# Will this change to a Trainium2 kernel pass its check?

The kernel runs 3 model parts in a row (aimv2, helium, llama1b) on the 8 cores of one Trainium2 chip. It is written with Tile and Bass and kept as a source tree under src/, which a build step joins into one file. The check builds it, runs it in the instruction-level simulator with the race detector on, and compares the outputs with a reference. The source before the change passes.

## The change

~~~diff
--- a/src/common/arena.py
+++ b/src/common/arena.py
@@ -20,12 +20,12 @@
     rows=(0, 1, 2, 3), q=4, k=5, v=6, table=7,
     scores=(0, 1, 2, 3), weights=(4, 7), mix=(5, 6), project=(7, 1, 2, 3),
     gate=(4, 4, 6, 4), up=(5, 5, 7, 5), hidden=(0, 1), down=((6, 7), (2, 3), (2, 3), (2, 3)),
-    fold=(2, 6, 2, 2), out=(2, 3, 0, 3),
+    fold=(2, 6, 2, 0), out=(2, 3, 0, 3),
 )
 HELIUM = SimpleNamespace(
     norm=(1, 0), raw=(6, 6, 4), swapped=(7, 7, 5), scores=((6, 7), (6, 7), (4, 5)), weights=(0, 1), project=(2, 6, 7),
 )
-LLAMA1B = SimpleNamespace(chain=3, qkv=2, past=2, values=2, keys=(4, 5))
+LLAMA1B = SimpleNamespace(chain=3, qkv=2, past=2, values=2, keys=(2, 3, 4, 5))
 class Arena:
     def __init__(self, nc, stack):
         self.nc = nc
--- a/src/helium/loads.py
+++ b/src/helium/loads.py
@@ -8,11 +8,13 @@
         src = k.ins[f"helium_w_{name}"][first : first + 1024, :].rearrange("(k p) c -> p k c", p=P)
         loads.append((w, w[:, :, c : c + n], src))
     return loads
-def load_angles(k, b, after):
+def load_angles(k, b):
     loads = [(raw, raw[:], k.ins[name][:, :].rearrange("(t p) c -> p t c", p=P)) for raw, name in ((b.cosn, "helium_cos"), (b.sinn, "helium_sin"))]
-    k.stream.load("load_angles", loads, after=after)
+    k.stream.load("load_angles", loads)
 def load_front(k, b, after):
-    k.stream.load("load_helium", rows(k, b, 0) + rows(k, b, 1), after=after)
+    low, high = rows(k, b, 0), rows(k, b, 1)
+    k.stream.load("load_helium", low[:1] + high, after=after)
+    k.stream.load("load_helium_kv", low[1:], queue="scalar", after=after)
 def load_back(k, b, after):
     src = k.ins["helium_w_o"][:, :].rearrange("(k p) c -> p k c", p=P)
     k.stream.load("load_helium_o", pieces(b.wo, b.wo[:], src, 8), after=after)
--- a/src/llama1b/cache.py
+++ b/src/llama1b/cache.py
@@ -19,5 +19,5 @@
     lane.over(bank, c.keysT)
 def steps(k, c):
     act, dve = (k.act, k.nc.scalar.copy), (k.dve, k.nc.vector.tensor_copy)
-    return [(turn, c, 2 * i, BANKS[i % 2], *(act, dve)[i % 2]) for i in range(4)]
+    return [(turn, c, 2 * i, BANKS[i], *(act, dve)[i % 2]) for i in range(4)]
 
--- a/src/llama1b/plan.py
+++ b/src/llama1b/plan.py
@@ -16,16 +16,14 @@
     "xs": ([P, 2, SEQS], BF16),
     "ownT": ([SEQS, QUARTERS, P], BF16),
     "mixq": ([P, QUARTERS, HEAD], BF16),
+    "trigr": ([SEQS, 2, 2, 32], F32),
 }
-FRONT = {
+TURN_A = {"turnA": ([SEQS, HEADS + 1, HEAD], F32), "vnew": ([SEQS, HEAD], BF16)}
+TURN_B = {"turnB": ([SEQS, HEADS + 1, HEAD], F32), "knew": ([P, SEQS], BF16)}
+TURNED = {"turned": ([SEQS, HEADS + 1, HEAD], BF16)}
+SPREAD = {
+    "spread": ([P, PAIRS * (ROWS + 8)], BF16),
     "trig": ([SEQS, 2, 2, 32], F32),
-    "trigr": ([SEQS, 2, 2, 32], F32),
-    "turnA": ([SEQS, HEADS + 1, HEAD], F32),
-    "turnB": ([SEQS, HEADS + 1, HEAD], F32),
-    "turned": ([SEQS, HEADS + 1, HEAD], BF16),
-    "spread": ([P, PAIRS * (ROWS + 8)], BF16),
-    "knew": ([P, SEQS], BF16),
-    "vnew": ([SEQS, HEAD], BF16),
 }
 TAIL = {
     "sq": ([P, KT, SEQS], BF16),
@@ -47,9 +45,12 @@
         self.at = {}
         self.lay(CACHE, arena.ENTRY, arena.ENTRY_END)
         self.lay(FRONT_A, arena.TWIN2, arena.TWIN2_END)
-        self.lay(FRONT_B, arena.WEIGHTS1, arena.WEIGHTS1 + 6 * arena.K)
+        self.lay(SPREAD, self.lay(FRONT_B, arena.WEIGHTS1, arena.WEIGHTS1 + 4 * arena.K), arena.WEIGHTS1 + 6 * arena.K)
         self.lay(BACK, arena.RECEIVE, arena.RECEIVE + 8 * arena.K)
         self.lay(EARLY, work_at, arena.WORK2_END)
-        self.lay(FRONT, arena.HIDDEN1, arena.HIDDEN1_END)
+        rows = arena.HIDDEN1
+        self.lay(TURN_A, rows, rows + 1408)
+        self.lay(TURN_B, rows + 2 * 1408, rows + 3 * 1408)
+        self.lay(TURNED, rows + 4 * 1408, rows + 4 * 1408 + 704)
         self.lay(TAIL, self.receive(RECEIVE, receive_at, arena.RECEIVE_END), arena.SLAB)
 
--- a/src/llama1b/scores.py
+++ b/src/llama1b/scores.py
@@ -42,7 +42,7 @@
         nc.tensor.matmul(new[0:ROWS, 0:SEQS], c.spread[:, j * ROWS : (j + 1) * ROWS], c.knew[:], start=j == 0, stop=False)
     c.at["scored new"] = pe.add(nc.tensor.matmul(new[0:ROWS, 0:SEQS], ident[0:ROWS, 0:ROWS], k.consts.own_key[:], start=False, stop=True))
     pe.over(c.spread, c.knew, c.keysT, past, new)
-def weights(k, c):
+def exponents(k, c):
     nc, act, dve = k.nc, k.act, k.dve
     past, new = k.bank[PASTS], k.bank[NEW]
     dve.wait(c.at["scored"])
@@ -54,9 +54,11 @@
     act.wait(n)
     act.add(softmax.exponents(nc, c.weights[:, 0:PAST], past[0:ROWS, :], c.nmax[:, 2:3], c.rsum[:, 0:1]))
     n = act.add(softmax.exponents(nc, c.weights[:, PAST:], new[0:ROWS, 0:SEQS], c.nmax[:, 2:3], c.rsum[:, 1:2]))
-    k.give(n, PASTS, NEW)
+    c.at["powered"] = k.give(n, PASTS, NEW)
     act.over(past, new, c.nmax)
-    dve.wait(n)
+def divide(k, c):
+    nc, dve = k.nc, k.dve
+    dve.wait(c.at["powered"])
     n = dve.add(nc.vector.tensor_tensor(c.rsum[:, 2:3], c.rsum[:, 0:1], c.rsum[:, 1:2], ALU.add))
     dve.wait(n)
     c.at["weighed"] = softmax.divide(k, c.weights[:], c.rsum[:, 2:3], c.rinv[:])
--- a/src/schedule.py
+++ b/src/schedule.py
@@ -45,11 +45,11 @@
     return [
         (a_loads.load_entry, a),
         (consts.first,), CUT,
-        (a_loads.load_index,), (a_loads.load_mlp, a),
+        (a_loads.load_index,), (a_loads.load_mlp, a), (h_loads.load_angles, b),
         (warm, 7, 4), (turn, a, 0), (copy, a, 0, dve), (squares, a, 0), (warm, 7, 3), CUT,
         (gains.turn, 7, 1), CUT,
         (turn, a, 1), (copy, a, 1, dve), (squares, a, 1), (turn, a, 2), (copy, a, 2, dve), (squares, a, 2),
-        (turn, a, 3), (copy, a, 3, dve), (squares, a, 3), (warm, 7, 1), (a_norm.roots, a),
+        (turn, a, 3), (copy, a, 3, dve), (squares, a, 3), (warm, 7, 1), (a_norm.roots, a), (l_loads.load_cache, c, "k", [0], []),
         (a_loads.load_own, a),
         (consts.rest,), (h_weights.constants, b), CUT,
     ]
@@ -74,7 +74,7 @@
         (project, a, 1), (send_x1, a, 1), gain(dve, a.wg, range(3)), (mix, a, 0),
         (project, a, 2), (send_x1, a, 2), (send_mix, a, 0), gain(dve, a.wg, range(3, 8)), gain(act, a.wu, range(2)),
         (project, a, 3), (send_x1, a, 3), gain(dve, a.wu, range(4, 8)), gain(act, a.wu, range(2, 4)), (warm, 4, 6),
-        (sq, a, 1, dve), (h_loads.load_angles, b, [a.x1R[1]]), (h_loads.load_front, b, [a.x1R[1]]),
+        (sq, a, 1, dve), (h_loads.load_front, b, [a.x1R[1]]),
         (up, a, 1, 0), (sums, a, 1), (roots, a, 1), (up, a, 1, 1), (activate, a, 1),
         (up, a, 2, 0), (sq, a, 2, dve), (turn, a, 1), (h_weights.twice, b), (sums, a, 2), (roots, a, 2), (warm, 2, 1),
         (down, a, 1, dve, act), (send_down, a, 1),
@@ -91,26 +91,28 @@
     swap, values, table, rotate, own = h_qkv.swap, h_qkv.values, h_norm.table, h_qkv.rotate, h_project.own_columns
     mix = lambda t: [(h_att.mix, b, t, 0), (h_att.mix, b, t, 1), (h_att.send, b, t)]
     return [
-        (sq, a, b, 0, act), (h_loads.load_back, b, [a.zR[0]]), (l_loads.load_queries, c, [a.zR[0]]), (l_loads.load_cache, c, "k", [0], [a.zR[0]]),
+        (sq, a, b, 0, act), (h_loads.load_back, b, [a.zR[0]]), (l_loads.load_queries, c, [a.zR[0]]),
         (products, a, b, 0, 0), (sums, b, 0), (roots, b, 0), (products, a, b, 0, 1), (rounded, b, 0), (values, b, 0), (swap, b, 0), (table, b, 0),
         (turn, a, 3), (rotate, b, 0), (own, a, b, 0), (warm, 4, 3),
         (scores, b, 0, 0), (scores, b, 0, 1), (fold, a, 2), (send_z, a, 2), (warm, 4, 3), (divide, b, 0, 0), (weights, b, 0, 0, dve), (warm, 4, 1),
         (divide, b, 0, 1), (weights, b, 0, 1, dve), (warm, 4, 1), *mix(0),
-        (down, a, 3, dve, act), (send_down, a, 3), (a_up.squares, a, 0, act), (up, a, 0, 0), (a_up.sums, a, 0), (a_up.roots, a, 0), (a_fold.rows, a, 1),
+        (down, a, 3, dve, act), (send_down, a, 3), (a_up.squares, a, 0, act), (up, a, 0, 0), (a_fold.rows, a, 1),
         (sq, a, b, 1, dve), (products, a, b, 1, 0), (sums, b, 1), (roots, b, 1), (products, a, b, 1, 1), (rounded, b, 1), (values, b, 1),
+        (a_up.sums, a, 0), (a_up.roots, a, 0),
         (h_project.run, b, 0), (l_loads.load_front, c, [b.mixR[0]]), (l_loads.load_cache, c, "k", [1], [b.mixR[0]]),
-        (swap, b, 1), (l_enter.pick, b, c), (l_enter.send, c), (table, b, 1), (rotate, b, 1), (own, a, b, 1), (fold, a, 3), (send_z, a, 3),
-        (up, a, 0, 1), (a_up.activate, a, 0), keys[0], (scores, b, 1, 0), (scores, b, 1, 1), (a_fold.rows, a, 2), (a_fold.rows, a, 3),
-        (turn, a, 0), (divide, b, 1, 0), (divide, b, 1, 1), keys[1], (warm, 3, 2),
+        (swap, b, 1), (l_enter.pick, b, c), (l_enter.send, c), (table, b, 1), (rotate, b, 1), (own, a, b, 1),
+        (scores, b, 1, 0), (scores, b, 1, 1), keys[0], (fold, a, 3), (send_z, a, 3), keys[1], (up, a, 0, 1), (a_fold.rows, a, 2),
         (l_enter.gain, c), (l_loads.load_cache, c, "v", [0, 1], [c.xR]), (l_loads.load_back, c, [c.xR]),
-        (l_qkv.products, c, 0), (l_enter.sums, c), (l_enter.roots, c), (l_qkv.tables, c), (l_qkv.scale_tables, c), (l_qkv.products, c, 1),
-        (l_qkv.rotate, c), (weights, b, 1, 0, act), (weights, b, 1, 1, act), keys[2], keys[3], *mix(1), (outputs.send_first, a, b), (outputs.store_first, a, b),
-        (l_scores.spread, c), (warm, 2, 2), (l_scores.scores, c), (sq, a, b, 2, dve), (l_scores.weights, c),
-        (products, a, b, 2, 0), (sums, b, 2), (products, a, b, 2, 1), (rounded, b, 2), (l_mix.turn, c), (roots, b, 2), (values, b, 2), (swap, b, 2),
-        (l_mix.values, c), (table, b, 2), (rotate, b, 2), (own, a, b, 2), (warm, 6, 1), (l_mix.lift, c), (l_mix.send, c),
+        (divide, b, 1, 0), (divide, b, 1, 1), (l_qkv.products, c, 0), (l_enter.sums, c), (l_enter.roots, c), (a_up.activate, a, 0),
+        (l_qkv.tables, c), (l_qkv.scale_tables, c), (l_qkv.products, c, 1),
+        (l_qkv.rotate, c), (weights, b, 1, 0, act), (weights, b, 1, 1, act), keys[2], keys[3],
+        (l_scores.spread, c), *mix(1), (outputs.send_first, a, b), (turn, a, 0), (a_fold.rows, a, 3), (l_scores.scores, c), (sq, a, b, 2, dve),
+        (l_scores.exponents, c), (products, a, b, 2, 0), (sums, b, 2), (roots, b, 2), (products, a, b, 2, 1), (l_scores.divide, c), (rounded, b, 2),
+        (l_mix.turn, c), (table, b, 2), (swap, b, 2), (values, b, 2),
+        (l_mix.values, c), (rotate, b, 2), (own, a, b, 2), (warm, 6, 2), (l_mix.lift, c), (l_mix.send, c),
         (scores, b, 2, 0), (scores, b, 2, 1), (down, a, 0, dve, act), (send_down, a, 0), (divide, b, 2, 0), (divide, b, 2, 1),
-        (weights, b, 2, 0, dve), (weights, b, 2, 1, act), *mix(2), (l_project.run, b, c), (h_project.run, b, 1), (fold, a, 0), (a_fold.rows, a, 0),
-        (warm, 3, 6), (h_project.run, b, 2),
+        (weights, b, 2, 0, dve), (weights, b, 2, 1, act), *mix(2), (outputs.store_first, a, b), (l_project.run, b, c), (h_project.run, b, 1), (fold, a, 0),
+        (a_fold.rows, a, 0), (warm, 3, 2), (h_project.run, b, 2),
         (outputs.send_last, a, b, c), (outputs.store_last, a, b, c),
     ]
 
~~~

## Review

The diff moves outputs.store_first, a_fold.rows, the fold of tile 3 and the K-cache load in src/schedule.py, and changes AIMV2.fold and LLAMA1B.keys in src/common/arena.py. What order do the calls of the enter list and the aimv2 list stand in before the change, and under which names are the functions that move imported?

~~~text
$ cat -n src/schedule.py | sed -n '1,80p'
1	from contextlib import ExitStack
2	from src import outputs
3	from src.aimv2 import attention as a_att
4	from src.aimv2 import fold as a_fold
5	from src.aimv2 import loads as a_loads
6	from src.aimv2 import mlp_down as a_down
7	from src.aimv2 import mlp_up as a_up
8	from src.aimv2 import norm as a_norm
9	from src.aimv2 import plan as a_plan
10	from src.aimv2 import project as a_project
11	from src.aimv2 import qkv as a_qkv
12	from src.common import arena, consts, exchange, gains
13	from src.common.core import Core
14	from src.common.play import CUT, play
15	from src.common.warm import warm
16	from src.helium import attention as h_att
17	from src.helium import loads as h_loads
18	from src.helium import norm as h_norm
19	from src.helium import plan as h_plan
20	from src.helium import project as h_project
21	from src.helium import qkv as h_qkv
22	from src.helium import weights as h_weights
23	from src.llama1b import cache as l_cache
24	from src.llama1b import enter as l_enter
25	from src.llama1b import loads as l_loads
26	from src.llama1b import mix as l_mix
27	from src.llama1b import plan as l_plan
28	from src.llama1b import project as l_project
29	from src.llama1b import qkv as l_qkv
30	from src.llama1b import scores as l_scores
31	def run(tc, ins, outs):
32	    with ExitStack() as stack:
33	        k = Core(tc, ins, outs, stack)
34	        a = a_plan.Plan(k.arena)
35	        b = h_plan.Plan(k.arena, a.receive_end)
36	        c = l_plan.Plan(k.arena, b.work_end, b.receive_end)
37	        k.gains = gains.Gains(k.arena, k.consts.end, arena.CONSTS_END)
38	        with exchange.opened(tc, a.received + b.received + c.received, 32) as k.exchange, tc.manual_schedule():
39	            play(k, "enter", enter(k, a, b, c))
40	            play(k, "aimv2", aimv2(k, a, b, c))
41	            play(k, "helium", helium(k, a, b, c))
42	def enter(k, a, b, c):
43	    dve = k.dve
44	    turn, copy, squares = a_norm.turn, a_norm.copy, a_norm.squares
45	    return [
46	        (a_loads.load_entry, a),
47	        (consts.first,), CUT,
48	        (a_loads.load_index,), (a_loads.load_mlp, a),
49	        (warm, 7, 4), (turn, a, 0), (copy, a, 0, dve), (squares, a, 0), (warm, 7, 3), CUT,
50	        (gains.turn, 7, 1), CUT,
51	        (turn, a, 1), (copy, a, 1, dve), (squares, a, 1), (turn, a, 2), (copy, a, 2, dve), (squares, a, 2),
52	        (turn, a, 3), (copy, a, 3, dve), (squares, a, 3), (warm, 7, 1), (a_norm.roots, a),
53	        (a_loads.load_own, a),
54	        (consts.rest,), (h_weights.constants, b), CUT,
55	    ]
56	def aimv2(k, a, b, c):
57	    act, dve = k.act, k.dve
58	    scores, exponents, weights, copy, mix, send_mix = a_att.scores, a_att.exponents, a_att.weights, a_att.copy, a_att.mix, a_att.send
59	    project, send_x1 = a_project.run, a_project.send
60	    gain = lambda lane, w, tiles: (a_up.gains, a, lane, w, tiles)
61	    scale = lambda lane, half, tiles: (h_weights.scale, b, lane, half, tiles)
62	    sq, up, sums, roots = a_up.squares, a_up.products, a_up.sums, a_up.roots
63	    activate, turn, down, send_down = a_up.activate, a_up.turn, a_down.run, a_down.send
64	    queries, keys, values = a_qkv.copy_queries, a_qkv.copy_keys, a_qkv.copy_values
65	    return [
66	        (a_qkv.gains_qk, a), (a_qkv.gains_v, a), (a_norm.diagonals, a), (a_qkv.products_qk, a),
67	        (a_qkv.products_v, a, range(6)), (queries, a, 1, 1), (keys, a), (queries, a, 2, 2),
68	        (scores, a, 1), (a_qkv.products_v, a, (6, 7)), (scores, a, 2), (scores, a, 3), (exponents, a, 1), (values, a),
69	        (queries, a, 0, 1), (scores, a, 0), (exponents, a, 2),
70	        (warm, 4, 2), (weights, a, 1), (exponents, a, 3), (warm, 5, 2), (copy, a, 1, dve), (mix, a, 1), (send_mix, a, 1),
71	        (weights, a, 2), (warm, 6, 1), (copy, a, 2, act), (exponents, a, 0), (mix, a, 2), (send_mix, a, 2),
72	        (weights, a, 3), (warm, 5, 2), (copy, a, 3, dve), (mix, a, 3), (send_mix, a, 3),
73	        (gains.turn, 4, 2), (weights, a, 0), (warm, 6, 1), (copy, a, 0, act), (warm, 4, 3),
74	        (project, a, 1), (send_x1, a, 1), gain(dve, a.wg, range(3)), (mix, a, 0),
75	        (project, a, 2), (send_x1, a, 2), (send_mix, a, 0), gain(dve, a.wg, range(3, 8)), gain(act, a.wu, range(2)),
76	        (project, a, 3), (send_x1, a, 3), gain(dve, a.wu, range(4, 8)), gain(act, a.wu, range(2, 4)), (warm, 4, 6),
77	        (sq, a, 1, dve), (h_loads.load_angles, b, [a.x1R[1]]), (h_loads.load_front, b, [a.x1R[1]]),
78	        (up, a, 1, 0), (sums, a, 1), (roots, a, 1), (up, a, 1, 1), (activate, a, 1),
79	        (up, a, 2, 0), (sq, a, 2, dve), (turn, a, 1), (h_weights.twice, b), (sums, a, 2), (roots, a, 2), (warm, 2, 1),
80	        (down, a, 1, dve, act), (send_down, a, 1),
~~~

Those lines gave the imports, the enter list and the aimv2 list up to line 80; the helium list is in the diff itself. Hazards so far: tiles relaid at WEIGHTS1, HIDDEN1 and in EARLY, four key banks, fold bank 0. How does src/common/arena.py, touched by the diff, place the regions and banks?

~~~text
$ cat -n src/common/arena.py | sed -n '1,80p'
1	from types import SimpleNamespace
2	from src.common.types import BF16, F32, P
3	SLAB = 207 * 1024
4	BANKS = 8
5	K = 1024
6	ENTRY, ENTRY_KEYS, ENTRY_END = 0, 16 * K, 24 * K
7	WEIGHTS1, WEIGHTS1_END = 24 * K, 49 * K
8	WORK1, WORK1_END = 49 * K, 88 * K
9	SOFTMAX1 = WORK1
10	HEADS1 = WORK1 + 8 * K
11	HIDDEN1, HIDDEN1_END = WORK1 + 12 * K, WORK1 + 12 * K + 7040
12	DOWN1 = WORK1_END - 11 * K
13	WEIGHTS2, WEIGHTS2_END = 88 * K, 112 * K
14	TWIN2, TWIN2_END = WEIGHTS2 + 8 * K, WEIGHTS2 + 16 * K
15	WORK2, WORK2_END = 112 * K, 132 * K
16	CONSTS, CONSTS_END = 132 * K, 136 * K
17	RECEIVE, RECEIVE_END = 136 * K, 206 * K
18	assert RECEIVE_END <= SLAB
19	AIMV2 = SimpleNamespace(
20	    rows=(0, 1, 2, 3), q=4, k=5, v=6, table=7,
21	    scores=(0, 1, 2, 3), weights=(4, 7), mix=(5, 6), project=(7, 1, 2, 3),
22	    gate=(4, 4, 6, 4), up=(5, 5, 7, 5), hidden=(0, 1), down=((6, 7), (2, 3), (2, 3), (2, 3)),
23	    fold=(2, 6, 2, 2), out=(2, 3, 0, 3),
24	)
25	HELIUM = SimpleNamespace(
26	    norm=(1, 0), raw=(6, 6, 4), swapped=(7, 7, 5), scores=((6, 7), (6, 7), (4, 5)), weights=(0, 1), project=(2, 6, 7),
27	)
28	LLAMA1B = SimpleNamespace(chain=3, qkv=2, past=2, values=2, keys=(4, 5))
29	class Arena:
30	    def __init__(self, nc, stack):
31	        self.nc = nc
32	        self.slab = stack.enter_context(nc.sbuf_tensor("slab", [P, SLAB // 2], BF16))
33	        self.base = nc.sbuf_base - SLAB
34	        self.bank = [stack.enter_context(nc.psum_tensor(f"bank{i}", [P, 512], F32)) for i in range(BANKS)]
35	        self.used = {}
36	    def place(self, name, shape, dtype, at, end=SLAB):
37	        size = 2 if dtype == BF16 else 4
38	        for n in shape[1:]:
39	            size *= n
40	        assert at % 64 == 0 and at + size <= end, (name, at, size, end)
41	        tensor = self.nc.alloc_sbuf_tensor_at(name, list(shape), dtype, offset=self.base + at)
42	        self.used[name] = (at, at + size)
43	        return tensor, -(-(at + size) // 64) * 64
44	    def lay(self, places, at, end, prefix=""):
45	        out = {}
46	        for name, (shape, dtype) in places.items():
47	            out[name], at = self.place(prefix + name, shape, dtype, at, end)
48	        return out, at
49	def wide(bank):
50	    return bank.bitcast(BF16)
~~~

The arena gave HIDDEN1 at 61 K, ending 7040 bytes later; WEIGHTS1 24 K to 49 K; banks are fixed and place checks the 64-byte alignment and the end. Which tiles in src/llama1b/plan.py, the file of the diff's tables, lie where?

~~~text
$ cat -n src/llama1b/plan.py | sed -n '1,70p'
1	from src.common import arena
2	from src.common.places import Places, per
3	from src.common.types import BF16, CORES, F32, P
4	from src.llama1b.config import HEAD, HEADS, KT, OUT, PAIRS, PAST, QUARTERS, ROWS, SEQS, TILES
5	CACHE = {
6	    **per(2, "kc", [P, SEQS // 2, TILES, HEAD], BF16),
7	    "vc": ([P, SEQS, TILES, HEAD], BF16),
8	    "keysT": ([P, PAIRS, PAST], BF16),
9	}
10	FRONT_A = {"wq": ([P, KT, HEADS * HEAD], BF16)}
11	FRONT_B = {"wkv": ([P, CORES, 2, 2, HEAD], BF16)}
12	BACK = {"wo": ([P, KT, OUT], BF16)}
13	EARLY = {
14	    "cosn": ([SEQS, 32], BF16),
15	    "sinn": ([SEQS, 32], BF16),
16	    "xs": ([P, 2, SEQS], BF16),
17	    "ownT": ([SEQS, QUARTERS, P], BF16),
18	    "mixq": ([P, QUARTERS, HEAD], BF16),
19	}
20	FRONT = {
21	    "trig": ([SEQS, 2, 2, 32], F32),
22	    "trigr": ([SEQS, 2, 2, 32], F32),
23	    "turnA": ([SEQS, HEADS + 1, HEAD], F32),
24	    "turnB": ([SEQS, HEADS + 1, HEAD], F32),
25	    "turned": ([SEQS, HEADS + 1, HEAD], BF16),
26	    "spread": ([P, PAIRS * (ROWS + 8)], BF16),
27	    "knew": ([P, SEQS], BF16),
28	    "vnew": ([SEQS, HEAD], BF16),
29	}
30	TAIL = {
31	    "sq": ([P, KT, SEQS], BF16),
32	    "xg": ([P, KT, SEQS], BF16),
33	    "weights": ([ROWS, PAST + SEQS], BF16),
34	    "weightsT": ([P, TILES, ROWS], BF16),
35	    "mixs": ([P, 2, SEQS], BF16),
36	    "ys": ([SEQS, OUT], BF16),
37	    "mean": ([SEQS, 1], F32),
38	    "r": ([SEQS, 1], F32),
39	    "nmax": ([ROWS, 3], F32),
40	    "rsum": ([ROWS, 3], F32),
41	    "rinv": ([ROWS, 1], F32),
42	}
43	RECEIVE = {"xR": ([P, CORES, 2, SEQS], BF16), "mixR": ([P, CORES, 2, SEQS], BF16), "yN": ([SEQS, CORES, OUT], BF16)}
44	class Plan(Places):
45	    def __init__(self, arena_, work_at, receive_at):
46	        super().__init__(arena_, "l_")
47	        self.at = {}
48	        self.lay(CACHE, arena.ENTRY, arena.ENTRY_END)
49	        self.lay(FRONT_A, arena.TWIN2, arena.TWIN2_END)
50	        self.lay(FRONT_B, arena.WEIGHTS1, arena.WEIGHTS1 + 6 * arena.K)
51	        self.lay(BACK, arena.RECEIVE, arena.RECEIVE + 8 * arena.K)
52	        self.lay(EARLY, work_at, arena.WORK2_END)
53	        self.lay(FRONT, arena.HIDDEN1, arena.HIDDEN1_END)
54	        self.lay(TAIL, self.receive(RECEIVE, receive_at, arena.RECEIVE_END), arena.SLAB)
~~~

The llama plan showed kc0 first in ENTRY at offset 0, and turnA, turnB and turned formerly in a row at HIDDEN1. The diff leaves 1408 bytes between their bounds there and loads kc0 in enter. Which tiles does the aimv2 plan lay, and with what shapes?

~~~text
$ grep -rnE 'self\.lay\(|self\.place\(|per\(|": \(\[|arena\.(ENTRY|HIDDEN1|WEIGHTS1|TWIN2|WORK)|^(HEAD|HEADS|KT|PAIRS|PAST|ROWS|SEQS|TILES|OUT|QUARTERS)\b' src/aimv2
src/aimv2/config.py:2:TILES = TOKENS // 128
src/aimv2/config.py:4:KT = WIDTH // 128
src/aimv2/plan.py:6:    **per(TILES, "x", [P, KT * P], BF16),
src/aimv2/plan.py:7:    **per(2, "junk", [P, KT * P], BF16),
src/aimv2/plan.py:8:    "diag": ([P, 2, TILES, P], BF16),
src/aimv2/plan.py:9:    "table": ([P, TOKENS], F32),
src/aimv2/plan.py:11:TURNED = {"hT": ([P, KT, TOKENS], BF16)}
src/aimv2/plan.py:12:SQUARES = per(TILES, "sq", [P, KT, P], BF16)
src/aimv2/plan.py:14:    **per(PARTS, "w1", [P, 2, STEP, P], BF16),
src/aimv2/plan.py:15:    "w1v": ([P, KT, P], BF16),
src/aimv2/plan.py:16:    "wo": ([P, KT, P], BF16),
src/aimv2/plan.py:17:    "wg": ([P, KT, HIDDEN], BF16),
src/aimv2/plan.py:18:    "wu": ([P, KT, HIDDEN], BF16),
src/aimv2/plan.py:19:    "wd": ([P, 3, KT * P], BF16),
src/aimv2/plan.py:21:SOFTMAX = {**per(TILES, "P", [P, TOKENS], BF16), **per(TILES, "PT", [P, TILES, P], BF16)}
src/aimv2/plan.py:22:HEADS = {
src/aimv2/plan.py:23:    "qT": ([P, TOKENS], BF16),
src/aimv2/plan.py:24:    "kT": ([P, TOKENS], BF16),
src/aimv2/plan.py:25:    "v": ([P, TILES, P], BF16),
src/aimv2/plan.py:27:ROWS = {
src/aimv2/plan.py:28:    **per(2, "tanh", [P, HIDDEN], F32),
src/aimv2/plan.py:29:    **per(2, "gate", [P, HIDDEN], F32),
src/aimv2/plan.py:30:    **per(2, "hid", [P, HIDDEN], BF16),
src/aimv2/plan.py:33:    "xs": ([P, TILES, P], BF16),
src/aimv2/plan.py:34:    **per(TILES, "mixs", [P, P], BF16),
src/aimv2/plan.py:35:    **per(TILES, "x1f", [P, P], F32),
src/aimv2/plan.py:36:    **per(TILES, "x1s", [P, P], BF16),
src/aimv2/plan.py:37:    **per(TILES, "ys", [P, P], BF16),
src/aimv2/plan.py:38:    **per(TILES, "yn", [P, P], BF16),
src/aimv2/plan.py:39:    "ssq": ([P, TILES], F32),
src/aimv2/plan.py:40:    "r": ([P, TILES], F32),
src/aimv2/plan.py:41:    "high": ([P, TILES], BF16),
src/aimv2/plan.py:42:    "low": ([P, TILES], F32),
src/aimv2/plan.py:43:    **per(TILES, "nmax", [P, 1], F32),
src/aimv2/plan.py:44:    **per(TILES, "rsum", [P, 1], F32),
src/aimv2/plan.py:45:    **per(TILES, "rinv", [P, 1], F32),
src/aimv2/plan.py:46:    **per(TILES, "mean", [P, 1], F32),
src/aimv2/plan.py:47:    **per(TILES, "rh", [P, 1], F32),
src/aimv2/plan.py:48:    **per(TILES, "c", [P, 1], F32),
src/aimv2/plan.py:50:DOWN = {**per(TILES, "dns", [P, KT, P], BF16), **per(TILES, "hidT", [P, 3, P], BF16)}
(55 lines in all)
~~~

The llama plan showed wkv at WEIGHTS1, where the diff now adds spread and trig, and EARLY, where it adds trigr. The diff's load_cache now passes no wait. Which loads and over calls stand in src?

~~~text
$ grep -rnE 'def (load|over|after|wait|add|give|take|need|lay|per|receive|cover|store|send)\b|load_cache|stream\.load|def load_|\.over\(' src
src/aimv2/norm.py:12:    k.pe.over(p.x[t], bank)
src/aimv2/norm.py:20:    lane.over(bank, p.hT)
src/aimv2/norm.py:25:    k.act.over(p.x[t], junk, p.ssq)
src/aimv2/norm.py:31:    k.pool.over(p.ssq, p.r)
src/aimv2/norm.py:43:    dve.over(p.r, p.high, p.low, p.diag)
src/aimv2/norm.py:51:    k.pe.over(p.diag)
src/aimv2/norm.py:54:    k.act.over(bank, p.table)
src/aimv2/project.py:11:    k.pe.over(p.wo, p.mixR[t], p.xs)
src/aimv2/project.py:14:    k.dve.over(p.x1s[t])
src/aimv2/project.py:16:    k.dve.over(bank, p.x1f[t])
src/aimv2/project.py:17:def send(k, p, t):
src/aimv2/fold.py:9:    k.pe.over(p.dnR[t])
src/aimv2/fold.py:13:    k.dve.over(bank, p.x1f[t], p.ys[t])
src/aimv2/fold.py:14:def send(k, p, t):
src/aimv2/fold.py:22:    k.pe.over(p.ys[t])
src/aimv2/fold.py:25:    k.act.over(bank, p.yn[t])
src/aimv2/attention.py:11:    k.pe.over(p.qT, p.kT, bank)
src/aimv2/attention.py:28:    k.act.over(bank, p.mixs[t])
src/aimv2/attention.py:29:def send(k, p, t):
src/aimv2/mlp_down.py:20:        lane.over(bank, p.dns[t])
src/aimv2/mlp_down.py:21:    k.pe.over(p.wd, p.hidT[t])
src/aimv2/mlp_down.py:22:def send(k, p, t):
src/aimv2/mlp_up.py:14:    lane.over(w)
src/aimv2/mlp_up.py:17:    lane.over(p.x1R[t], p.sq[t])
src/aimv2/mlp_up.py:29:    k.pe.over(p.x1R[t], p.wg, p.wu, gate, up)
src/aimv2/mlp_up.py:37:    k.dve.over(p.rh[t], p.c[t])
src/aimv2/mlp_up.py:44:    k.act.over(p.rh[t])
src/aimv2/mlp_up.py:49:    k.dve.over(gate, p.tanh[i])
src/aimv2/mlp_up.py:53:    k.dve.over(up, p.gate[i], p.c[t], p.hid[i])
src/aimv2/mlp_up.py:62:    k.pe.over(p.hid[i])
src/aimv2/mlp_up.py:66:    k.act.over(bank, p.hidT[t])
src/aimv2/loads.py:4:def load_entry(k, p):
src/aimv2/loads.py:10:    k.stream.load("load_gains", [gains.load_entry(k), *gains.loads(k, k.gains.first, gains.FIRST)], queue="scalar")
src/aimv2/loads.py:11:    k.stream.load("load_entry", rows + weights)
src/aimv2/loads.py:12:def load_index(k):
src/aimv2/loads.py:15:def load_own(k, p):
src/aimv2/loads.py:18:def load_mlp(k, p):
src/aimv2/loads.py:20:    k.stream.load("load_mlp", [
src/aimv2/qkv.py:14:        k.dve.over(tensor)
src/aimv2/qkv.py:19:    k.act.over(p.w1v)
(137 lines in all)
~~~

The lists showed part of the aimv2 tiles (no offsets yet) and some of the over calls; the loads' ordering did not show. The diff moves fold.rows and store_first apart, and gives fold 3 bank 0. Which engine, bank and tile do fold and rows use in src/aimv2/fold.py?

~~~text
$ cat -n src/aimv2/fold.py | sed -n '1,26p'
1	from src.common import matmul
2	from src.common.arena import AIMV2, wide
3	from src.common.types import ALU, CORES, P
4	def run(k, p, t):
5	    nc, number, bank = k.nc, AIMV2.fold[t], k.bank[AIMV2.fold[t]]
6	    out = bank[:, 0:P]
7	    k.take(k.pe, number)
8	    n = k.pe.add(matmul.accumulate(nc, out, [(k.consts.ident[:], p.dnR[t][:, r, :]) for r in range(CORES)]))
9	    k.pe.over(p.dnR[t])
10	    k.dve.wait(n)
11	    p.at["folded", t] = n = k.dve.add(nc.vector.tensor_tensor(p.ys[t][:], out, p.x1f[t][:], ALU.add))
12	    k.give(n, number)
13	    k.dve.over(bank, p.x1f[t], p.ys[t])
14	def send(k, p, t):
15	    k.exchange.gather(p.zR[t - 1][:], p.ys[t][:], "R p c -> S p R c")
16	def rows(k, p, t):
17	    nc, number, bank = k.nc, AIMV2.out[t], k.bank[AIMV2.out[t]]
18	    out = wide(bank)[:, 0:P]
19	    k.take(k.pe, number)
20	    k.pe.wait(p.at["folded", t])
21	    n = k.pe.add(nc.tensor.transpose(out, p.ys[t][:], k.consts.ident[:]))
22	    k.pe.over(p.ys[t])
23	    k.act.wait(n)
24	    k.give(k.act.add(nc.scalar.copy(p.yn[t][:], out)), number)
25	    k.act.over(bank, p.yn[t])
~~~

The diff moves outputs.store_first past the third helium tile's attention. Which tiles do send_first and store_first in src/outputs.py use?

~~~text
$ cat -n src/outputs.py | sed -n '1,60p'
1	from src.common.types import P
2	def rows(a, t):
3	    return a.yN[t], lambda r: a.yN[t][:, r, :], a.yn[t][:]
4	def block(b, t):
5	    return b.yN[t], lambda r: b.yN[t][:, r, :], b.ys[t][:]
6	def y0(k, a, t):
7	    return k.outs[0][t * P : (t + 1) * P, :].rearrange("p (r c) -> p r c", c=P), a.yN[t][:]
8	def y1(k, b, t):
9	    return k.outs[1][t * P : (t + 1) * P, :], b.yN[t][:]
10	def send_first(k, a, b):
11	    k.exchange.collect([rows(a, 1), rows(a, 2), rows(a, 3), block(b, 0)])
12	def store_first(k, a, b):
13	    k.exchange.store([y0(k, a, 1), y0(k, a, 2), y0(k, a, 3), y1(k, b, 0)])
14	def send_last(k, a, b, c):
15	    k.exchange.gather(c.yN[:], c.ys[:], "R b c -> S b R c")
16	    k.exchange.collect([rows(a, 0), block(b, 1), block(b, 2)])
17	    k.exchange.close()
18	def store_last(k, a, b, c):
19	    sp = k.nc.sync
20	    early = a.mixR + a.x1R + a.dnR + a.zR + a.yN[1:] + b.mixR + b.yN[:1] + [c.xR, c.mixR, *c.kc, c.vc, c.wo, c.wq, c.wkv, b.wo]
21	    sp.keepalive_nop([sp.lower_ap(t[:]) for t in early])
22	    k.exchange.store([y0(k, a, 0), y1(k, b, 1), (k.outs[2][:, :], c.yN[:]), y1(k, b, 2)])
~~~

send_first collects yn 3 (outputs.py 3, 11), which fold.rows writes (fold.py 24); the diff puts rows 3 after send_first, formerly before. Such a read could precede its write. How do collect and gather in the exchange get their ordering and sources?

~~~text
$ grep -rnE '.*' src/common/exchange.py
1:from contextlib import contextmanager
2:from concourse import mybir
3:from concourse.libnrt import ArmIdentity
4:from concourse.replica_groups import get_dma_mask_from_physical
5:from src.common.types import CORES, EVERYONE
6:NODE = 128
7:class Exchange:
8:    def __init__(self, tc, handle):
9:        self.tc, self.cc = tc, handle
10:        self.free = list(handle.sems)
11:        self.sent, self.count, self.sources = self.free.pop(0), 0, []
12:        self.where = {arm.logical: arm.pa for arm in (ArmIdentity(i, n=NODE) for i in range(NODE))}
13:        masks = [get_dma_mask_from_physical(self.where[r].phys, self.where[0].phys) for r in range(CORES)]
14:        self.arrivals = sum(bin(mask).count("1") for mask in masks)
15:    def broadcast(self, received, sent, **pattern):
16:        sem = self.free.pop(0)
17:        inc = self.cc.remote_dma_broadcast_einops(received, sent, remote_sem=sem, local_sem=self.sent, **pattern)
18:        self.count += self.tc.nc.gpsimd.remote_dma_broadcast_local_sem_inc
19:        self.sources.append(sent)
20:        self.cc.wait_inc(sem, inc, acquire=[received])
21:    def gather(self, received, sent, pattern):
22:        self.broadcast(received, sent, repeat=pattern)
23:    def scatter(self, received, sent, pattern):
24:        self.broadcast(received, sent, rearrange=pattern)
25:    def close(self):
26:        self.cc.wait_inc(self.sent, self.count, acquire_for_writing=self.sources, block_collective=True)
27:    def arms(self, engine):
28:        for arm in self.tc.SwitchCoreId([engine], n=NODE):
29:            rank = arm.logical % CORES
30:            yield arm, rank, self.where[arm.logical - rank]
31:    def collect(self, moves):
32:        sems = [self.free.pop(0) for _ in moves]
33:        for arm, rank, root in self.arms(mybir.EngineType.Pool):
34:            mask = get_dma_mask_from_physical(arm.pa.phys, root.phys)
35:            for sem, (_, slot, sent) in zip(sems, moves):
36:                self.cc.remote_dma(slot(rank), sent, remote_sem=sem, pid=root.pnc, routing_id=root.rid, dma_engine_mask=mask)
37:            if rank == 0:
38:                for sem, (buffer, _, _) in zip(sems, moves):
39:                    self.cc.wait_inc(sem, self.arrivals, acquire=[buffer[:]])
40:    def store(self, pairs):
(48 lines in all)
~~~

collect emits each remote_dma at its own place, and passes the received buffer to wait_inc as acquire (exchange.py 31-39), so nothing there awaits a later write of yn 3. Where does the library handle remote_dma and a source not yet written?

~~~text
$ grep -rnE 'def (remote_dma|wait_inc|remote_dma_broadcast|remote_dma_broadcast_einops|keepalive_nop)\b|acquire_for_writing|[Uu]ninit|before (it is|being) written|never written|not (yet )?written|unwritten' lib/concourse
(library or docs, not printed)
~~~

The listing named lib/concourse/tile.py lines 629 to 789 for the collective's acquire rules, and timeline_sim.py line 176 for a field check_uninitialized_reads whose default is True. What do tile.py lines 622 to 700 say for a remote_dma source, yn 3 here, that rows writes only afterwards?

~~~text
$ cat -n lib/concourse/tile.py | sed -n '622,700p'
(library or docs, not printed)
~~~

tile.py says that Tile itself assigns a completion semaphore to a send without local_sem, as in collect; a later writer likely waits for its read. Whether other tensors filled the bytes of yn 3 earlier is open. Where do yn, tanh, gate and hid lie in src/aimv2/plan.py?

~~~text
$ cat -n src/aimv2/plan.py | sed -n '1,80p'
1	from src.aimv2.config import HIDDEN, KT, PARTS, STEP, TILES, TOKENS
2	from src.common import arena
3	from src.common.places import Places, per
4	from src.common.types import BF16, CORES, F32, P
5	ENTRY = {
6	    **per(TILES, "x", [P, KT * P], BF16),
7	    **per(2, "junk", [P, KT * P], BF16),
8	    "diag": ([P, 2, TILES, P], BF16),
9	    "table": ([P, TOKENS], F32),
10	}
11	TURNED = {"hT": ([P, KT, TOKENS], BF16)}
12	SQUARES = per(TILES, "sq", [P, KT, P], BF16)
13	WEIGHTS = {
14	    **per(PARTS, "w1", [P, 2, STEP, P], BF16),
15	    "w1v": ([P, KT, P], BF16),
16	    "wo": ([P, KT, P], BF16),
17	    "wg": ([P, KT, HIDDEN], BF16),
18	    "wu": ([P, KT, HIDDEN], BF16),
19	    "wd": ([P, 3, KT * P], BF16),
20	}
21	SOFTMAX = {**per(TILES, "P", [P, TOKENS], BF16), **per(TILES, "PT", [P, TILES, P], BF16)}
22	HEADS = {
23	    "qT": ([P, TOKENS], BF16),
24	    "kT": ([P, TOKENS], BF16),
25	    "v": ([P, TILES, P], BF16),
26	}
27	ROWS = {
28	    **per(2, "tanh", [P, HIDDEN], F32),
29	    **per(2, "gate", [P, HIDDEN], F32),
30	    **per(2, "hid", [P, HIDDEN], BF16),
31	}
32	WORK = {
33	    "xs": ([P, TILES, P], BF16),
34	    **per(TILES, "mixs", [P, P], BF16),
35	    **per(TILES, "x1f", [P, P], F32),
36	    **per(TILES, "x1s", [P, P], BF16),
37	    **per(TILES, "ys", [P, P], BF16),
38	    **per(TILES, "yn", [P, P], BF16),
39	    "ssq": ([P, TILES], F32),
40	    "r": ([P, TILES], F32),
41	    "high": ([P, TILES], BF16),
42	    "low": ([P, TILES], F32),
43	    **per(TILES, "nmax", [P, 1], F32),
44	    **per(TILES, "rsum", [P, 1], F32),
45	    **per(TILES, "rinv", [P, 1], F32),
46	    **per(TILES, "mean", [P, 1], F32),
47	    **per(TILES, "rh", [P, 1], F32),
48	    **per(TILES, "c", [P, 1], F32),
49	}
50	DOWN = {**per(TILES, "dns", [P, KT, P], BF16), **per(TILES, "hidT", [P, 3, P], BF16)}
51	RECEIVE = {
52	    **per(TILES, "mixR", [P, CORES, P], BF16),
53	    **per(TILES, "x1R", [P, CORES, P], BF16),
54	    **per(TILES, "dnR", [P, CORES, P], BF16),
55	    **per(TILES - 1, "zR", [P, CORES, P], BF16),
56	    **per(TILES, "yN", [P, CORES, P], BF16),
57	}
58	class Plan(Places):
59	    def __init__(self, arena_):
60	        super().__init__(arena_, "a_")
61	        self.at = {}
62	        self.lay(ENTRY, arena.ENTRY, arena.ENTRY_KEYS)
63	        self.lay(TURNED, arena.ENTRY_KEYS, arena.ENTRY_END)
64	        self.lay(SQUARES, arena.ENTRY_KEYS, arena.ENTRY_END)
65	        self.lay(WEIGHTS, arena.WEIGHTS1, arena.WEIGHTS1_END)
66	        self.lay(SOFTMAX, arena.SOFTMAX1, arena.HEADS1)
67	        self.lay(HEADS, arena.HEADS1, arena.HIDDEN1)
68	        self.lay(ROWS, arena.HIDDEN1, arena.HIDDEN1_END)
69	        self.lay(WORK, arena.HIDDEN1_END, arena.DOWN1)
70	        self.lay(DOWN, arena.DOWN1, arena.WORK1_END)
71	        self.receive_end = self.receive(RECEIVE, arena.RECEIVE, arena.RECEIVE_END)
~~~

The schedule list is handed to play, imported from src/common/play.py (schedule.py 14). If play reorders or interleaves list entries, rows 3 might still precede send_first. Does play run the entries in list order, and what does CUT do?

~~~text
$ cat -n src/common/play.py | sed -n '1,60p'
1	CUT = "cut"
2	OUTSIDE = ("send", "store", "load")
3	def play(k, name, steps):
4	    inside, count = [], 0
5	    def flush():
6	        nonlocal count
7	        if inside:
8	            with k.section(f"{name}{count}"):
9	                for fn, *args in inside:
10	                    fn(k, *args)
11	            inside.clear()
12	            count += 1
13	    for step in steps:
14	        if step == CUT:
15	            flush()
16	        elif step[0].__name__.split("__")[-1].startswith(OUTSIDE):
17	            flush()
18	            step[0](k, *step[1:])
19	        else:
20	            inside.append(step)
21	    flush()
~~~

play runs steps in list order and flushes before a send (play.py 13-20), so send_first is emitted before rows 3. plan.py 32-38 and 69 place yn 3 in WORK after HIDDEN1; no other tile over its bytes was printed. Still open: the index t=0 uses in tanh, gate and hid, the kc0 load, the key banks. Does the check report the early read of yn 3?

## Verdict

1. The change moves a_fold.rows for tile 3 from before *mix(1) and outputs.send_first to after both. 2. src/outputs.py 3 and 11: send_first collects a.yn[3]. src/aimv2/fold.py 24: rows writes yn[t] on the scalar engine. Before, the list order put that write ahead of the send. 3. Now play (src/common/play.py 13-20) flushes the pending steps and emits the send at its own place, so the write of yn[3] follows in the program. collect (exchange.py 31-39) issues remote_dma at once, and its wait_inc names the received buffer in acquire, not yn[3]; moving store_first later does not delay that read. 4. collect passes no local_sem; Tile itself assigns such a send a completion semaphore, and the later write likely waits for the read. That makes a race less likely, and cannot supply the missing data. 5. yn[3] lies in WORK (aimv2/plan.py 32-38, 69), apart from the tiles laid in HIDDEN1; its bytes are likely unwritten when the send reads them. 6. Left open: whether turnA, turnB and turned at HIDDEN1 spare the tanh, gate and hid that tile 0 uses; kc0 in enter over x bytes without a named wait (llama plan.py 48, aimv2 plan.py 62); the moved loads' queues; key banks 2 to 5; fold bank 0, which fold.py 7 takes and 12 gives. These weigh less than the read of yn[3], which comes out as a bad read.

Forecast: bad read.

## The check

~~~text
tile_stack_aimv2_helium_llama1b.py: 45 modules, 1640 lines
E   concourse.bass_interp.WorkerFailure: Worker process crashed during simulation: 1 (exit code 1), 2 (exit code 1), 3 (exit code 1), 5 (exit code 1), 6 (exit code 1), 7 (exit code 1), 8 (exit code 1)
E   Worker 1 raised RuntimeError: Attempt to read data for sbuf tensor timed_kernel/a_yn3_164 (id: 77) accessed memory that's uninitialized [len(self.mem_ids) = 244]
E   caused by RuntimeError: in instruction I-1971: OpDebugInfo(OpDebugInfoData { op_name: None, tensorizer_id: None, filename: Some("tile_stack_aimv2_helium_llama1b.py"), lineno: Some(891), bass_funcname: Some("common_exchange__Exchange.collect"), kernel_name: Some("test_tile_stack_aimv2_helium_llama1b:timed_kernel"), 
E   (The other workers' errors are in this exception's `raised`, and on stderr.)
1 failed
~~~

## Finding the cause

The check confirmed the early read: collect found a_yn3 uninitialized on worker 1. The likely cure is to put rows 3 ahead of send_first. How do the lines of the changed helium list in src/schedule.py stand, and which steps lie between fold 3 and send_first?

~~~text
$ cat -n src/schedule.py | sed -n '86,120p'
86	def helium(k, a, b, c):
87	    act, dve = k.act, k.dve
88	    scores, divide, weights, keys = h_att.scores, h_att.divide, h_att.weights, l_cache.steps(k, c)
89	    up, turn, down, send_down, fold, send_z = a_up.products, a_up.turn, a_down.run, a_down.send, a_fold.run, a_fold.send
90	    sq, products, sums, roots, rounded = h_norm.squares, h_qkv.products, h_norm.sums, h_norm.roots, h_qkv.rounded
91	    swap, values, table, rotate, own = h_qkv.swap, h_qkv.values, h_norm.table, h_qkv.rotate, h_project.own_columns
92	    mix = lambda t: [(h_att.mix, b, t, 0), (h_att.mix, b, t, 1), (h_att.send, b, t)]
93	    return [
94	        (sq, a, b, 0, act), (h_loads.load_back, b, [a.zR[0]]), (l_loads.load_queries, c, [a.zR[0]]),
95	        (products, a, b, 0, 0), (sums, b, 0), (roots, b, 0), (products, a, b, 0, 1), (rounded, b, 0), (values, b, 0), (swap, b, 0), (table, b, 0),
96	        (turn, a, 3), (rotate, b, 0), (own, a, b, 0), (warm, 4, 3),
97	        (scores, b, 0, 0), (scores, b, 0, 1), (fold, a, 2), (send_z, a, 2), (warm, 4, 3), (divide, b, 0, 0), (weights, b, 0, 0, dve), (warm, 4, 1),
98	        (divide, b, 0, 1), (weights, b, 0, 1, dve), (warm, 4, 1), *mix(0),
99	        (down, a, 3, dve, act), (send_down, a, 3), (a_up.squares, a, 0, act), (up, a, 0, 0), (a_fold.rows, a, 1),
100	        (sq, a, b, 1, dve), (products, a, b, 1, 0), (sums, b, 1), (roots, b, 1), (products, a, b, 1, 1), (rounded, b, 1), (values, b, 1),
101	        (a_up.sums, a, 0), (a_up.roots, a, 0),
102	        (h_project.run, b, 0), (l_loads.load_front, c, [b.mixR[0]]), (l_loads.load_cache, c, "k", [1], [b.mixR[0]]),
103	        (swap, b, 1), (l_enter.pick, b, c), (l_enter.send, c), (table, b, 1), (rotate, b, 1), (own, a, b, 1),
104	        (scores, b, 1, 0), (scores, b, 1, 1), keys[0], (fold, a, 3), (send_z, a, 3), keys[1], (up, a, 0, 1), (a_fold.rows, a, 2),
105	        (l_enter.gain, c), (l_loads.load_cache, c, "v", [0, 1], [c.xR]), (l_loads.load_back, c, [c.xR]),
106	        (divide, b, 1, 0), (divide, b, 1, 1), (l_qkv.products, c, 0), (l_enter.sums, c), (l_enter.roots, c), (a_up.activate, a, 0),
107	        (l_qkv.tables, c), (l_qkv.scale_tables, c), (l_qkv.products, c, 1),
108	        (l_qkv.rotate, c), (weights, b, 1, 0, act), (weights, b, 1, 1, act), keys[2], keys[3],
109	        (l_scores.spread, c), *mix(1), (outputs.send_first, a, b), (turn, a, 0), (a_fold.rows, a, 3), (l_scores.scores, c), (sq, a, b, 2, dve),
110	        (l_scores.exponents, c), (products, a, b, 2, 0), (sums, b, 2), (roots, b, 2), (products, a, b, 2, 1), (l_scores.divide, c), (rounded, b, 2),
111	        (l_mix.turn, c), (table, b, 2), (swap, b, 2), (values, b, 2),
112	        (l_mix.values, c), (rotate, b, 2), (own, a, b, 2), (warm, 6, 2), (l_mix.lift, c), (l_mix.send, c),
113	        (scores, b, 2, 0), (scores, b, 2, 1), (down, a, 0, dve, act), (send_down, a, 0), (divide, b, 2, 0), (divide, b, 2, 1),
114	        (weights, b, 2, 0, dve), (weights, b, 2, 1, act), *mix(2), (outputs.store_first, a, b), (l_project.run, b, c), (h_project.run, b, 1), (fold, a, 0),
115	        (a_fold.rows, a, 0), (warm, 3, 2), (h_project.run, b, 2),
116	        (outputs.send_last, a, b, c), (outputs.store_last, a, b, c),
117	    ]
~~~

rows 3 takes bank 3 by AIMV2.out (arena.py 23, fold.py 17-19), and spread and scores in src/llama1b/scores.py now stand around it in the diff. Which banks do spread and scores take and give, and may rows 3 hold or meet bank 3 there?

~~~text
$ cat -n src/llama1b/scores.py | sed -n '1,66p'
1	from src.common import softmax
2	from src.common.arena import LLAMA1B, wide
3	from src.common.types import ACT, ALU
4	from src.llama1b.config import HEAD, HEADS, PAIRS, PAST, ROWS, SCALE, SEQS
5	TURN, PASTS, NEW = LLAMA1B.chain, LLAMA1B.past, LLAMA1B.chain
6	def spread(k, c):
7	    nc, pe, act, dve = k.nc, k.pe, k.act, k.dve
8	    bank, ident = k.bank[TURN], k.consts.ident
9	    k.take(pe, TURN)
10	    pe.wait(c.at["rotated"])
11	    out = wide(bank)[:, 0 : (HEADS + 1) * SEQS].rearrange("p (h b) -> p h b", h=HEADS + 1)
12	    for h in range(HEADS + 1):
13	        for s in range(2):
14	            inst = nc.tensor.transpose(out[s * HEAD : (s + 1) * HEAD, h, :], c.turned[:, h, :], ident[0:SEQS, 0:SEQS])
15	    n = pe.add(inst)
16	    pe.over(c.turned)
17	    matrix = c.spread[:].rearrange("p (j c) -> p j c", j=PAIRS)
18	    done = []
19	    for s, lane in enumerate((act, dve)):
20	        lane.wait(n)
21	        k.take(lane, "llama tables")
22	        rows = slice(s * HEAD, (s + 1) * HEAD)
23	        dst, src = matrix[rows, :, 4 * s : 4 * s + HEADS], out[rows, 0:HEADS, s::2].rearrange("p h j -> p j h")
24	        if lane is act:
25	            lane.add(nc.scalar.activation(dst, src, ACT.Copy, scale=SCALE))
26	            done.append(lane.add(nc.scalar.copy(c.knew[rows, :], out[rows, HEADS, :])))
27	        else:
28	            lane.add(nc.vector.tensor_scalar(dst, src, SCALE, None, ALU.mult))
29	            done.append(lane.add(nc.vector.tensor_copy(c.knew[rows, :], out[rows, HEADS, :])))
30	        lane.over(bank, c.spread, c.knew)
31	    c.at["spread"] = k.give(tuple(done), TURN)
32	def scores(k, c):
33	    nc, pe = k.nc, k.pe
34	    past, new, ident = k.bank[PASTS], k.bank[NEW], k.consts.ident
35	    k.take(pe, PASTS, NEW)
36	    pe.wait(c.at["spread"], *(c.at[x] for x in c.at if x[0] == "keys"))
37	    for j in range(PAIRS):
38	        one = dict(start=j == 0, stop=j == PAIRS - 1)
39	        inst = nc.tensor.matmul(past[0:ROWS, :], c.spread[:, j * ROWS : (j + 1) * ROWS], c.keysT[:, j, :], **one)
40	    c.at["scored"] = pe.add(inst)
41	    for j in range(PAIRS):
42	        nc.tensor.matmul(new[0:ROWS, 0:SEQS], c.spread[:, j * ROWS : (j + 1) * ROWS], c.knew[:], start=j == 0, stop=False)
43	    c.at["scored new"] = pe.add(nc.tensor.matmul(new[0:ROWS, 0:SEQS], ident[0:ROWS, 0:ROWS], k.consts.own_key[:], start=False, stop=True))
44	    pe.over(c.spread, c.knew, c.keysT, past, new)
45	def exponents(k, c):
46	    nc, act, dve = k.nc, k.act, k.dve
47	    past, new = k.bank[PASTS], k.bank[NEW]
48	    dve.wait(c.at["scored"])
49	    dve.add(softmax.negated_max(nc, c.nmax[:, 0:1], past[0:ROWS, :]))
50	    dve.wait(c.at["scored new"])
51	    n = dve.add(softmax.negated_max(nc, c.nmax[:, 1:2], new[0:ROWS, 0:SEQS]))
52	    dve.wait(n)
53	    n = dve.add(nc.vector.tensor_tensor(c.nmax[:, 2:3], c.nmax[:, 0:1], c.nmax[:, 1:2], ALU.min))
54	    act.wait(n)
55	    act.add(softmax.exponents(nc, c.weights[:, 0:PAST], past[0:ROWS, :], c.nmax[:, 2:3], c.rsum[:, 0:1]))
56	    n = act.add(softmax.exponents(nc, c.weights[:, PAST:], new[0:ROWS, 0:SEQS], c.nmax[:, 2:3], c.rsum[:, 1:2]))
57	    c.at["powered"] = k.give(n, PASTS, NEW)
58	    act.over(past, new, c.nmax)
59	def divide(k, c):
60	    nc, dve = k.nc, k.dve
61	    dve.wait(c.at["powered"])
62	    n = dve.add(nc.vector.tensor_tensor(c.rsum[:, 2:3], c.rsum[:, 0:1], c.rsum[:, 1:2], ALU.add))
63	    dve.wait(n)
64	    c.at["weighed"] = softmax.divide(k, c.weights[:], c.rsum[:, 2:3], c.rinv[:])
65	    dve.over(c.weights, c.rsum, c.rinv)
~~~

fold.py 19 and 24 take and give bank 3 through k.take and k.give. Where are those defined in src, and which steps elsewhere take banks, so that moving rows 3 ahead of send_first leaves bank 3 free?

~~~text
$ grep -rnE 'def take|def give|def section|\.take\(|CHAIN|LLAMA1B\.' src
src/aimv2/norm.py:46:    k.take(k.pe, number)
src/aimv2/project.py:8:    k.take(k.pe, number)
src/aimv2/fold.py:7:    k.take(k.pe, number)
src/aimv2/fold.py:19:    k.take(k.pe, number)
src/aimv2/attention.py:6:    k.take(k.pe, AIMV2.scores[t])
src/aimv2/mlp_down.py:11:        k.take(k.pe, AIMV2.down[t][g])
src/aimv2/mlp_up.py:22:        k.take(k.pe, GATE[t], UP[t])
src/aimv2/mlp_up.py:41:    k.take(k.act, ("tanh", i))
src/aimv2/mlp_up.py:45:    k.take(k.dve, ("gate", i), ("hid", i))
src/aimv2/mlp_up.py:58:    k.take(k.pe, TURN[i])
src/aimv2/qkv.py:23:    k.take(pe, Q, K)
src/aimv2/qkv.py:36:        k.take(pe, V)
src/common/gains.py:29:    k.take(k.pe, number)
src/common/core.py:15:    def take(self, lane, *names):
src/common/core.py:24:    def give(self, mark, *names):
src/common/lanes.py:44:    def section(self, name):
src/common/attention.py:28:    k.take(k.pe, number)
src/common/attention.py:42:    k.take(k.pe, number)
src/common/norms.py:20:    k.take(k.pe, number)
src/llama1b/mix.py:4:BANK, MIX = LLAMA1B.chain, LLAMA1B.values
src/llama1b/mix.py:8:    k.take(pe, BANK)
src/llama1b/mix.py:17:    k.take(dve, "llama tables")
src/llama1b/mix.py:26:    k.take(pe, MIX)
src/llama1b/mix.py:45:    k.take(pe, BANK)
src/llama1b/project.py:4:BANK = LLAMA1B.chain
src/llama1b/project.py:7:    k.take(k.pe, BANK)
src/llama1b/enter.py:5:BANK = LLAMA1B.chain
src/llama1b/enter.py:8:    k.take(k.pe, BANK)
src/llama1b/cache.py:4:BANKS = LLAMA1B.keys
src/llama1b/cache.py:7:    k.take(k.pe, number)
src/llama1b/scores.py:5:TURN, PASTS, NEW = LLAMA1B.chain, LLAMA1B.past, LLAMA1B.chain
src/llama1b/scores.py:9:    k.take(pe, TURN)
src/llama1b/scores.py:21:        k.take(lane, "llama tables")
src/llama1b/scores.py:35:    k.take(pe, PASTS, NEW)
src/llama1b/qkv.py:5:BANK = LLAMA1B.qkv
src/llama1b/qkv.py:23:        k.take(k.pe, BANK)
src/helium/norm.py:8:    k.take(lane, ("sq", t % 2))
src/helium/norm.py:24:    k.take(k.pe, number)
src/helium/project.py:11:    k.take(k.pe, number)
src/helium/attention.py:10:    k.take(k.pe, number)
(48 lines in all)
~~~

spread takes and gives bank 3 before rows 3, and scores takes it after (scores.py 9, 31, 35), so rows 3 may stand between. The index of tanh, gate and hid for tile 0, against turnA, turnB and turned at HIDDEN1, is still open. What is i in src/aimv2/mlp_up.py?

~~~text
$ cat -n src/aimv2/mlp_up.py | sed -n '1,68p'
1	from src.aimv2.config import EPS, GAIN_M, HID, HIDDEN, KT, STAT, turn_of
2	from src.common import matmul, norms
3	from src.common.arena import AIMV2, wide
4	from src.common.types import ACT, ALU, P
5	GATE, UP, TURN = AIMV2.gate, AIMV2.up, AIMV2.hidden
6	def gains(k, p, lane, w, tiles):
7	    for i in tiles:
8	        g = k.consts.gains1[:, GAIN_M + i : GAIN_M + i + 1]
9	        if lane is k.act:
10	            n = lane.add(k.nc.scalar.activation(w[:, i, :], w[:, i, :], ACT.Copy, scale=g))
11	        else:
12	            n = lane.add(lane.engine.tensor_scalar(w[:, i, :], w[:, i, :], g, None, ALU.mult))
13	        p.at["gained", id(w), i] = n
14	    lane.over(w)
15	def squares(k, p, t, lane):
16	    p.at["squared", t] = norms.square(k, lane, p.sq[t][:], p.x1R[t][:])
17	    lane.over(p.x1R[t], p.sq[t])
18	def products(k, p, t, part):
19	    nc, i = k.nc, turn_of(t) % 2
20	    gate, up = k.bank[GATE[t]], k.bank[UP[t]]
21	    if part == 0:
22	        k.take(k.pe, GATE[t], UP[t])
23	    for j in range(part * KT // 2, (part + 1) * KT // 2):
24	        one = dict(start=j == 0, stop=j == KT - 1)
25	        k.pe.wait(p.at.get(("gained", id(p.wg), j)), p.at.get(("gained", id(p.wu), j)))
26	        nc.tensor.matmul(gate[:, 0:HIDDEN], p.x1R[t][:, j, :], p.wg[:, j, :], **one)
27	        inst = nc.tensor.matmul(up[:, 0:HIDDEN], p.x1R[t][:, j, :], p.wu[:, j, :], **one)
28	    p.at["multiplied", t] = k.pe.add(inst)
29	    k.pe.over(p.x1R[t], p.wg, p.wu, gate, up)
30	def sums(k, p, t):
31	    p.at["summed", t] = norms.sums(k, TURN[turn_of(t) % 2], p.sq[t], STAT, p.at["squared", t])
32	def roots(k, p, t):
33	    n = norms.root(k, TURN[turn_of(t) % 2], p.mean[t], p.rh[t], 4 * EPS, p.at["summed", t])
34	    p.at["rooted", t] = n
35	    k.dve.wait(n)
36	    p.at["halved", t] = k.dve.add(k.nc.vector.scalar_tensor_tensor(p.c[t][:], p.rh[t][:], 2.0, p.rh[t][:], ALU.mult, ALU.mult))
37	    k.dve.over(p.rh[t], p.c[t])
38	def activate(k, p, t):
39	    nc, i = k.nc, turn_of(t) % 2
40	    gate, up = k.bank[GATE[t]], k.bank[UP[t]]
41	    k.take(k.act, ("tanh", i))
42	    k.act.wait(p.at["multiplied", t], p.at["rooted", t])
43	    n = k.act.add(nc.scalar.activation(p.tanh[i][:], gate[:, 0:HIDDEN], ACT.Tanh, scale=p.rh[t][:]))
44	    k.act.over(p.rh[t])
45	    k.take(k.dve, ("gate", i), ("hid", i))
46	    k.dve.wait(n)
47	    n = k.dve.add(nc.vector.scalar_tensor_tensor(p.gate[i][:], p.tanh[i][:], 1.0, gate[:, 0:HIDDEN], ALU.add, ALU.mult))
48	    k.give(n, GATE[t], ("tanh", i))
49	    k.dve.over(gate, p.tanh[i])
50	    k.dve.wait(n, p.at["halved", t])
51	    n = k.dve.add(nc.vector.scalar_tensor_tensor(p.hid[i][:], up[:, 0:HIDDEN], p.c[t][:], p.gate[i][:], ALU.mult, ALU.mult))
52	    p.at["hidden", t] = k.give(n, UP[t], ("gate", i))
53	    k.dve.over(up, p.gate[i], p.c[t], p.hid[i])
54	def turn(k, p, t):
55	    nc, i = k.nc, turn_of(t) % 2
56	    bank = k.bank[TURN[i]]
57	    out = wide(bank)[:, 0 : 3 * P].rearrange("p (j c) -> p j c", j=3)
58	    k.take(k.pe, TURN[i])
59	    k.pe.wait(p.at["hidden", t])
60	    n = k.pe.add(matmul.turn_blocks(nc, out, p.hid[i], k.consts.ident, HID))
61	    k.give(n, ("hid", i))
62	    k.pe.over(p.hid[i])
63	    k.act.wait(n)
64	    k.act.add(nc.scalar.copy(p.hidT[t][:, 0:2, :], out[:, 0:2, :]))
65	    p.at["turned", t] = k.give(k.act.add(nc.scalar.copy(p.hidT[t][0:96, 2, :], out[0:96, 2, :])), TURN[i])
66	    k.act.over(bank, p.hidT[t])
~~~

core.py lines 15 and 24 define take and give, named by the grep. Does take wait for the last give of the bank, and is there a state in which a name that was never given back makes a later take fail?

~~~text
$ cat -n src/common/core.py | sed -n '1,45p'
1	from src.common.arena import Arena
2	from src.common.consts import Consts
3	from src.common.lanes import Lanes
4	from src.common.stream import Stream
5	class Core(Lanes):
6	    def __init__(self, tc, ins, outs, stack):
7	        super().__init__(tc)
8	        self.nc, self.ins, self.outs = tc.nc, ins, outs
9	        self.arena = Arena(tc.nc, stack)
10	        self.bank = self.arena.bank
11	        self.consts = Consts(self.arena, self.touched)
12	        self.stream = Stream(tc)
13	        self.exchange = None
14	        self.held, self.busy = {}, set()
15	    def take(self, lane, *names):
16	        self.wait_for(lane, *names)
17	        for name in names:
18	            if isinstance(name, int):
19	                assert name not in self.busy, f"bank {name} is still in use"
20	                self.busy.add(name)
21	    def wait_for(self, lane, *names):
22	        assert not self.busy & set(names), f"of banks {names} one is still in use"
23	        lane.wait(*(self.held.get(name) for name in names))
24	    def give(self, mark, *names):
25	        for name in names:
26	            self.held[name] = mark
27	            self.busy.discard(name)
28	        return mark
~~~

The run's printed output names yn 3 on worker 1 only; the other workers' errors go to the log. Which reads do the other workers report in check.log, the same tile or another one?

~~~text
$ grep -rnE 'Worker [0-9] raised|raised RuntimeError|uninitialized|potentially conflicting|RaceCondition|SemaphoreRace' check.log
33:RuntimeError: Attempt to read data for sbuf tensor timed_kernel/a_yn3_164 (id: 77) accessed memory that's uninitialized [len(self.mem_ids) = 244]
51:RuntimeError: Attempt to read data for sbuf tensor timed_kernel/a_yn3_164 (id: 77) accessed memory that's uninitialized [len(self.mem_ids) = 244]
69:RuntimeError: Attempt to read data for sbuf tensor timed_kernel/a_yn3_164 (id: 77) accessed memory that's uninitialized [len(self.mem_ids) = 244]
87:RuntimeError: Attempt to read data for sbuf tensor timed_kernel/a_yn3_164 (id: 77) accessed memory that's uninitialized [len(self.mem_ids) = 244]
105:RuntimeError: Attempt to read data for sbuf tensor timed_kernel/a_yn3_164 (id: 77) accessed memory that's uninitialized [len(self.mem_ids) = 244]
123:RuntimeError: Attempt to read data for sbuf tensor timed_kernel/a_yn3_164 (id: 77) accessed memory that's uninitialized [len(self.mem_ids) = 244]
141:RuntimeError: Attempt to read data for sbuf tensor timed_kernel/a_yn3_164 (id: 77) accessed memory that's uninitialized [len(self.mem_ids) = 244]
156:E   Worker 1 raised RuntimeError: Attempt to read data for sbuf tensor timed_kernel/a_yn3_164 (id: 77) accessed memory that's uninitialized [len(self.mem_ids) = 244]
~~~

take asserts that a bank is free (core.py 15-23), and rows gives bank 3 back in its own step. All logged worker errors name a_yn3. Hidden rows of tile 0 use index turn_of(0) % 2 (mlp_up.py 39), whose value was not printed. Does the check pass once rows 3 stands directly ahead of send_first?

The message names a read of a_yn3 in uninitialized memory, issued by Exchange.collect. send_first collects a.yn[3] (src/outputs.py 3 and 11), and src/aimv2/fold.py 24 writes yn[t] in rows. play emits steps in list order and flushes before a send (src/common/play.py 13-20). In the changed src/schedule.py line 109 send_first stands ahead of turn 0 and rows 3, whereas the old list had rows 3 before *mix(1) and send_first. The remote_dma for yn[3] thus precedes the write in the program, and collect (exchange.py 31-39) names no mark of that write. The patch puts rows 3 directly before send_first. Bank 3 is free there, since spread gives it back (scores.py 31) before rows takes it, and scores takes it later (scores.py 35).

~~~diff
--- a/src/schedule.py
+++ b/src/schedule.py
@@ -106,7 +106,7 @@
         (divide, b, 1, 0), (divide, b, 1, 1), (l_qkv.products, c, 0), (l_enter.sums, c), (l_enter.roots, c), (a_up.activate, a, 0),
         (l_qkv.tables, c), (l_qkv.scale_tables, c), (l_qkv.products, c, 1),
         (l_qkv.rotate, c), (weights, b, 1, 0, act), (weights, b, 1, 1, act), keys[2], keys[3],
-        (l_scores.spread, c), *mix(1), (outputs.send_first, a, b), (turn, a, 0), (a_fold.rows, a, 3), (l_scores.scores, c), (sq, a, b, 2, dve),
+        (l_scores.spread, c), *mix(1), (a_fold.rows, a, 3), (outputs.send_first, a, b), (turn, a, 0), (l_scores.scores, c), (sq, a, b, 2, dve),
         (l_scores.exponents, c), (products, a, b, 2, 0), (sums, b, 2), (roots, b, 2), (products, a, b, 2, 1), (l_scores.divide, c), (rounded, b, 2),
         (l_mix.turn, c), (table, b, 2), (swap, b, 2), (values, b, 2),
         (l_mix.values, c), (rotate, b, 2), (own, a, b, 2), (warm, 6, 2), (l_mix.lift, c), (l_mix.send, c),
~~~

The build likely succeeds, since bank 3 is free at that point. The uninitialized read of a_yn3 should go away, because the copy into yn[3] now precedes the send, and the check likely passes. The remaining doubt is the HIDDEN1 layout and the early kc0 load, which may surface later.

~~~text
tile_stack_aimv2_helium_llama1b.py: 45 modules, 1640 lines
Relative error of output 0 in the simulator: 3.684e-03
Relative error of output 1 in the simulator: 6.046e-03
Relative error of output 2 in the simulator: 7.651e-03
1 passed
~~~

## Why

In the changed src/schedule.py, line 109 lists outputs.send_first ahead of a_fold.rows for tile 3. send_first passes a.yn[3] to collect as a source (src/outputs.py 3 and 11), and rows fills yn[t] by a copy on the scalar engine (src/aimv2/fold.py 24). play keeps list order (src/common/play.py 13-20), so the remote_dma that reads yn[3] is emitted before that copy. The first check stopped in Exchange.collect on an uninitialized read of a_yn3. The patch moved rows 3 alone, ahead of send_first and turn 0, and the check passed; the message ties the failure to the send. In these runs the kernel failed with the copy into yn[3] listed after send_first, and passed with it listed before, as in the source before the change.

Read before the verdict: src/schedule.py:1-80, src/common/arena.py:1-80, src/llama1b/plan.py:1-70, src/aimv2/fold.py:1-26, src/outputs.py:1-60, lib/concourse/tile.py:622-700, src/aimv2/plan.py:1-80, src/common/play.py:1-60.
